# Will this change to a Trainium2 kernel pass its check?

The kernel runs 3 model parts in a row (gemma270, modernb, openelm) on the 8 cores of one Trainium2 chip. It is written with Tile and Bass and kept as a source tree under src/, which a build step joins into one file. The check builds it, runs it in the instruction-level simulator with the race detector on, and compares the outputs with a reference. The source before the change passes.

## The change

~~~diff
--- a/src/modernb/attend.py
+++ b/src/modernb/attend.py
@@ -65,11 +65,10 @@
     stage = lambda f, a: 0 <= a < PAIRS and f(a)
     with pipe.section(ACT.Exp):
         for k in range(PAIRS + 4):
-            stage(att.scores, k), stage(att.top, k)
-            stage(att.normalize, k - 1), stage(att.turn, k - 1)
-            stage(att.exponentials, k)
-            stage(att.copy, k - 1)
-            stage(att.mix, k - 2), stage(att.out, k - 2)
+            stage(att.scores, k), stage(att.turn, k - 2), stage(att.mix, k - 3)
+            stage(att.top, k), stage(att.exponentials, k)
+            stage(att.normalize, k - 1)
+            stage(att.copy, k - 2), stage(att.out, k - 3)
         back.run(lambda n: pipe.fill(att.s[2], 2, n))
     return pipe.anchors
 
--- a/src/schedule.py
+++ b/src/schedule.py
@@ -107,14 +107,14 @@
     return ffn, ex
 def modernb(core, before, ex):
     weights = o_plan.weights(core.ins)
-    core.stream.queue(weights[:3])
+    core.stream.queue(weights[:1])
     end = m_qkv.front(core)
     m_qkv.send(core, ex)
     ex.close()
     core.stream.release("m.w_k", "m.w_v", "m.w_q")
     keys_values = core.tile("m.keys"), core.tile("m.vals")
     core.stream.hold(*keys_values)
-    core.stream.queue([*o_plan.cache(core)[1:], *weights[3:]])
+    core.stream.queue([*weights[1:3], *o_plan.cache(core)[1:], *weights[3:]])
     with behind(core, *end):
         before.add(warm=False)
         for g in (A, B):
~~~

## Review

Which PSUM and SBUF tiles do scores, top, normalize, turn, exponentials, copy, mix and out use in the attention pipeline file, and how deep are they rotated?

~~~text
$ cat -n src/modernb/attend.py | sed -n '1,80p'
1	from src.common.arena import view
2	from src.common.hw import ACT, ALU, AX, BF16, F32, P
3	from src.common.matmul import cols
4	from src.common.pipe import Pipe
5	from src.modernb.config import KEY_TILES, PAIRS
6	from src.modernb.project import Back
7	SCORE_BANKS, TURN_BANKS, MIX_BANKS = (0, 1, 2), (3, 4), (5, 6)
8	HALVES = slice(0, 64), slice(64, 128)
9	class Attention:
10	    def __init__(self, pipe):
11	        core = pipe.core
12	        self.pipe, self.core, self.nc = pipe, core, core.nc
13	        self.s = [pipe.bank(b, [512]) for b in SCORE_BANKS]
14	        self.turned = [view(pipe.bank(b, [512], BF16), KEY_TILES, P) for b in TURN_BANKS]
15	        self.mixed = [core.arena.bank(b, [512]) for b in MIX_BANKS]
16	        for b, tile in zip(MIX_BANKS, self.mixed):
17	            pipe.adopt(tile, self.mix_halves(b - MIX_BANKS[0]))
18	        self.p = [core.tmp("probs", [P, 512], BF16) for _ in range(2)]
19	        self.pt = [core.tmp("turned", [P, KEY_TILES, P], BF16) for _ in range(2)]
20	        self.stats = core.tmp("m_stats", [P, 3, PAIRS], F32, 1)
21	        self.q, self.keys, self.vals, self.mask, self.out_tile, self.ident = (core.tile(t) for t in ("m.q", "m.keys", "m.vals", "m.mask", "m.mix", "ident"))
22	    def mix_halves(self, a):
23	        return tuple((MIX_BANKS[a % 2], half) for half in range(2))
24	    def stat(self, row, a):
25	        return self.stats[:, row, a : a + 1]
26	    def scores(self, a):
27	        def emit():
28	            out, pick = self.s[a % 3][:, 0:512], self.keys[:, :, a, :].rearrange("p r (j i) -> p j r i", i=16)
29	            self.nc.tensor.matmul(out, self.q[:, a].rearrange("p s n -> p (s n)"), pick, start=True, stop=False)
30	            return self.nc.tensor.matmul(out, self.ident[:], self.mask[:], start=False, stop=True)
31	        self.pipe.pe(emit, reads=[self.q, self.keys, self.mask, self.ident], banks=[SCORE_BANKS[a % 3]])
32	    def top(self, a):
33	        emit = lambda: self.nc.vector.tensor_reduce(self.stat(0, a), self.s[a % 3][:, 0:512], AX.X, ALU.max, negate=True)
34	        self.pipe.dve(emit, writes=[(self.stats, (0, a))], banks=[SCORE_BANKS[a % 3]])
35	    def exponentials(self, a):
36	        p = self.p[a % 2]
37	        emit = lambda: self.nc.scalar.activation(p[:], self.s[a % 3][:, 0:512], ACT.Exp, bias=self.stat(0, a), accum_out=self.stat(1, a))
38	        self.pipe.act(emit, reads=[(self.stats, (0, a))], writes=[p, (self.stats, (1, a))], banks=[SCORE_BANKS[a % 3]], single=False)
39	    def normalize(self, a):
40	        v, p = self.nc.vector, self.p[a % 2]
41	        self.pipe.dve(lambda: v.reciprocal(self.stat(2, a), self.stat(1, a)), reads=[(self.stats, (1, a))], writes=[(self.stats, (2, a))])
42	        self.pipe.dve(lambda: v.tensor_scalar(p[:], p[:], self.stat(2, a), None, ALU.mult), reads=[p, (self.stats, (2, a))], writes=[p])
43	    def turn(self, a):
44	        def emit():
45	            for j in range(KEY_TILES):
46	                done = self.nc.tensor.transpose(self.turned[a % 2][:, j, :], self.p[a % 2][:, cols(j)], self.ident[:])
47	            return done
48	        self.pipe.pe(emit, reads=[self.p[a % 2], self.ident], banks=[TURN_BANKS[a % 2]])
49	    def copy(self, a):
50	        step, op = (self.pipe.dve, self.nc.vector.tensor_copy) if a % 3 == 1 else (self.pipe.act, self.nc.scalar.copy)
51	        step(lambda: op(self.pt[a % 2][:], self.turned[a % 2]), writes=[self.pt[a % 2]], banks=[TURN_BANKS[a % 2]])
52	    def mix(self, a):
53	        def emit():
54	            for j in range(KEY_TILES):
55	                done = self.nc.tensor.matmul(self.mixed[a % 2][:, 0:P], self.vals[:, j, cols(a)], self.pt[a % 2][:, j, :], start=j == 0, stop=j == KEY_TILES - 1)
56	            return done
57	        self.pipe.pe(emit, reads=[self.vals, self.pt[a % 2]], banks=self.mix_halves(a))
58	    def out(self, a):
59	        for rows, step, op, bank in zip(HALVES, (self.pipe.act, self.pipe.dve), (self.nc.scalar.copy, self.nc.vector.tensor_copy), self.mix_halves(a)):
60	            step(lambda: op(self.out_tile[rows, a, :], self.mixed[a % 2][rows, rows]), writes=[(self.out_tile, (a, bank))], banks=[bank])
61	def attend(core):
62	    pipe = Pipe(core, "m.attend")
63	    att = Attention(pipe)
64	    back = Back(pipe, (att.s[0], 0), (att.s[1], 1))
65	    stage = lambda f, a: 0 <= a < PAIRS and f(a)
66	    with pipe.section(ACT.Exp):
67	        for k in range(PAIRS + 4):
68	            stage(att.scores, k), stage(att.top, k)
69	            stage(att.normalize, k - 1), stage(att.turn, k - 1)
70	            stage(att.exponentials, k)
71	            stage(att.copy, k - 1)
72	            stage(att.mix, k - 2), stage(att.out, k - 2)
73	        back.run(lambda n: pipe.fill(att.s[2], 2, n))
74	    return pipe.anchors
~~~

The lines show three score banks, two turn banks, two mix banks and two buffers each for probs and turned, with every step going through pipe.pe, pipe.dve or pipe.act. Nothing of the pipe helper has been printed besides its import in attend.py line 4. How does it record reads, writes and banks, and does it order a step against another step on the same tile?

~~~text
$ cat -n src/common/pipe.py | sed -n '1,80p'
1	from contextlib import contextmanager
2	from src.common.hw import BANK_BYTES, BANK_F32, F32, width
3	from src.common.order import after
4	PE, DVE, ACTE = "pe", "dve", "act"
5	class Pipe:
6	    def __init__(self, core, name):
7	        self.core, self.name = core, name
8	        nc = core.nc
9	        self.engines = {PE: nc.tensor, DVE: nc.vector, ACTE: nc.scalar}
10	        self.sem = {e: core.tc.alloc_semaphore(f"{name}_{e}") for e in self.engines}
11	        self.count = dict.fromkeys(self.engines, 0)
12	        self.seen = {e: dict.fromkeys(self.engines, 0) for e in self.engines}
13	        self.knew = {}
14	        self.parts = {}
15	        self.bank_users = {}
16	        self.bank_tiles = {}
17	        self.used = {}
18	        self.anchors = []
19	    def bank(self, first, shape, dtype=F32):
20	        tile = self.core.arena.bank(first, shape, dtype)
21	        size = width(dtype)
22	        for n in shape:
23	            size *= n
24	        return self.adopt(tile, range(first, first + -(-size // BANK_BYTES)))
25	    def adopt(self, tile, banks):
26	        for b in banks:
27	            self.bank_tiles.setdefault(b, []).append(tile)
28	        return tile
29	    @contextmanager
30	    def section(self, func=None, behind=()):
31	        core, done = self.core, {}
32	        with core.tc.tile_critical(name=self.name, done=done) as section:
33	            if func is not None:
34	                core.act.enter(section, func)
35	            yield
36	            for tile, steps in self.used.values():
37	                for e, n in steps.items():
38	                    done.setdefault((self.sem[e], n), []).append(tile)
39	            for e, n in self.count.items():
40	                if n:
41	                    done.setdefault((self.sem[e], n), [])
42	        after(core, section, *behind)
43	        nc = core.nc
44	        self.anchors = [nc.tensor.nop(), nc.vector.nop(), nc.scalar.nop()]
45	        for x in self.anchors:
46	            after(core, x, section)
47	    def cells(self, item):
48	        tile, part = item if isinstance(item, tuple) else (item, None)
49	        mine = self.parts.setdefault(id(tile), {})
50	        cell = mine.setdefault(part, [None, {}])
51	        return tile, cell, list(mine.values()) if part is None else [cell] + ([mine[None]] if None in mine else [])
52	    def needs(self, e, reads, writes, banks):
53	        out = {}
54	        def want(f, n):
55	            if n > self.seen[e][f]:
56	                out[f] = max(out.get(f, 0), n)
57	        for x in reads:
58	            for writer, _ in self.cells(x)[2]:
59	                if writer and (writer[0] != e or e != PE):
60	                    want(*writer)
61	        for x in writes:
62	            for writer, readers in self.cells(x)[2]:
63	                for f, n in [*([writer] if writer else []), *readers.items()]:
64	                    if f != e:
65	                        want(f, n)
66	        for b in banks:
67	            for f, n in self.bank_users.get(b, {}).items():
68	                if f != e:
69	                    want(f, n)
70	        covered = lambda f, n: any(g != f and self.knew[g, m].get(f, 0) >= n for g, m in out.items())
71	        return {f: n for f, n in out.items() if not covered(f, n)}
72	    def step(self, e, emit, reads=(), writes=(), banks=(), single=True):
73	        engine = self.engines[e]
74	        needs = sorted(self.needs(e, reads, writes, banks).items())
75	        for f, n in needs:
76	            for g, m in {**self.knew[f, n], f: n}.items():
77	                self.seen[e][g] = max(self.seen[e][g], m)
78	        carried = needs.pop() if needs and single and e != PE else None
79	        for f, n in needs:
80	            engine.wait_ge(self.sem[f], n)
~~~

Lines 52 to 80 look up the recorded writers, readers and bank users and want a semaphore count from a step emitted earlier. How does the remainder of step update those records, and what do fill and pe do?

~~~text
$ cat -n src/common/pipe.py | sed -n '80,115p'
80	            engine.wait_ge(self.sem[f], n)
81	        ins = emit()
82	        if carried:
83	            ins.wait_op(self.sem[carried[0]], carried[1], "sem-ge")
84	        ins.then_inc(self.sem[e], 1)
85	        n = self.count[e] = self.count[e] + 1
86	        self.knew[e, n] = {**self.seen[e], e: n}
87	        for x in reads:
88	            tile, cell, _ = self.cells(x)
89	            cell[1][e] = n
90	            self.used.setdefault(id(tile), (tile, {}))[1][e] = n
91	        for x in writes:
92	            tile, cell, cells = self.cells(x)
93	            for c in cells if not isinstance(x, tuple) else [cell]:
94	                c[0], c[1] = (e, n), {}
95	            self.used.setdefault(id(tile), (tile, {}))[1][e] = n
96	        for b in banks:
97	            self.bank_users[b] = {e: n}
98	            for tile in self.bank_tiles[b]:
99	                self.used.setdefault(id(tile), (tile, {}))[1][e] = n
100	        return ins
101	    def pe(self, emit, reads=(), banks=()):
102	        return self.step(PE, emit, reads, (), banks)
103	    def fill(self, tile, bank, n):
104	        zeros, ident, pe = self.core.warm.operand(), self.core.tile("ident"), self.core.nc.tensor
105	        def emit():
106	            for _ in range(n):
107	                done = pe.matmul(tile[:, 0:BANK_F32], ident[:], zeros[:], start=True, stop=True)
108	            return done
109	        self.pe(emit, reads=[zeros, ident], banks=[bank])
110	    def dve(self, emit, reads=(), writes=(), banks=(), **how):
111	        return self.step(DVE, emit, reads, writes, banks, **how)
112	    def act(self, emit, reads=(), writes=(), banks=(), **how):
113	        return self.step(ACTE, emit, reads, writes, banks, **how)
~~~

Lines 86 to 99 of pipe.py replace the writer and bank user after each step has waited for the ones on other engines before it. The pipe lines seen so far make waits from records, so the queue change in the schedule now needs its surroundings. What do the lines around modernb in src/schedule.py do before and after the queue calls?

~~~text
$ cat -n src/schedule.py | sed -n '60,139p'
60	    consts.unpack_tables(core)
61	    m_load.key_positions(core)
62	    m_load.to_columns(core)
63	    m_load.mask(core)
64	def gemma(core):
65	    ex = g_qkv.exchange(core, 0)
66	    g_qkv.fill_tables(core, g_qkv.tables(core, 0, "k"))
67	    g_qkv.keys_values(core, 0, A, ex)
68	    sent, matmul = g_qkv.keys_values(core, 0, B, ex)
69	    ex.close()
70	    core.stream.queue([*g_plan.weights(core.ins, 1), *m_plan.weights(core.ins), o_plan.cache(core)[0]])
71	    g_qkv.fill_tables(core, g_qkv.tables(core, 0, "q"))
72	    with behind(core, matmul), as_written(core, "PE"):
73	        _, turned = g_qkv.queries(core, 0, A)
74	        last = g_qkv.queries(core, 0, B)
75	    core.stream.release("g0.w_k", "g0.w_v", "g0.w_q")
76	    with behind(core, turned, sent):
77	        g_load.mask(core)
78	    with behind(core, *last, sent):
79	        late_gains(core)
80	        late_tables(core)
81	    return second_layer(core, *first_layer(core))
82	def first_layer(core):
83	    stretches.first(core)
84	    _, q = stretches.behind_a(core, 0, Ffn(core, 0, A), g_qkv.tables(core, 1))
85	    ex = g_qkv.exchange(core, 1)
86	    g_qkv.send(core, 1, A, ex)
87	    core.stream.release("g0.w_o")
88	    ffn = Ffn(core, 0, B, guests=lambda pipe: q.guests(pipe, [0]))
89	    core.stream.release(*g_plan.gated_weights(0))
90	    return ffn, ex
91	def second_layer(core, before, ex):
92	    _, q = stretches.behind_b(core, 1, before)
93	    g_qkv.send(core, 1, B, ex)
94	    ex.close()
95	    core.stream.hold(core.tile("g1.keysB"), core.tile("g1.valsB"))
96	    core.stream.release("g1.w_k", "g1.w_v", "g1.w_q")
97	    ffn = Ffn(core, 1, A, guests=lambda pipe: q.guests(pipe, [0, 1]))
98	    stretches.behind_a(core, 1, ffn)
99	    m_qkv.take(core, core.nc.gpsimd)
100	    for name in ("m.q", "o.q"):
101	        core.nc.gpsimd.memset(core.tile(name)[:], 0.0)
102	    ex = m_qkv.exchange(core)
103	    core.stream.release("g1.w_o")
104	    ffn = Ffn(core, 1, B)
105	    core.stream.release(*g_plan.gated_weights(1))
106	    stretches.last(core, ffn)
107	    return ffn, ex
108	def modernb(core, before, ex):
109	    weights = o_plan.weights(core.ins)
110	    core.stream.queue(weights[:3])
111	    end = m_qkv.front(core)
112	    m_qkv.send(core, ex)
113	    ex.close()
114	    core.stream.release("m.w_k", "m.w_v", "m.w_q")
115	    keys_values = core.tile("m.keys"), core.tile("m.vals")
116	    core.stream.hold(*keys_values)
117	    core.stream.queue([*o_plan.cache(core)[1:], *weights[3:]])
118	    with behind(core, *end):
119	        before.add(warm=False)
120	        for g in (A, B):
121	            g_output.rows(core, g, (0, 3))
122	        for n in range(5):
123	            o_cache.key_columns(core, n)
124	    core.stream.release("o.k_past")
125	    with behind(core, arrived(core, *keys_values)):
126	        g_output.send(core)
127	    m_attend.attend(core)
128	    core.stream.release("m.w_o")
129	    m_ffn.ffn(core)
130	    core.stream.release("m.w_gate", "m.w_up", "m.w_down")
131	def openelm(core):
132	    with behind(core, o_qkv.take(core)):
133	        o_cache.value_rows(core)
134	    core.stream.release("o.v_past")
135	    values = o_qkv.values(core, o_qkv.qkv(core))
136	    o_qkv.place(core)
137	    for copy in values:
138	        core.nc.scalar.copy(*copy)
139	    o_attend.attend(core)
~~~

The schedule queues slices of a list called weights that o_plan supplies. Where in src are queue, hold, release, stream and the weights and cache functions defined and used?

~~~text
$ grep -rnE 'stream\.|def (queue|hold|release|weights|cache)|class Stream' src
src/modernb/plan.py:30:def weights(ins):
src/schedule.py:42:    stream.aside(nc.scalar, "gains", gains[0], consts.gain_pieces(0, g_config.early_gains(core.ins)))
src/schedule.py:44:    stream.aside(nc.scalar, "late_gains", gains[1], consts.gain_pieces(18, rows))
src/schedule.py:47:        stream.aside(nc.gpsimd, name, *load)
src/schedule.py:49:    stream.queue([x, weights[0], turn, *weights[1:]])
src/schedule.py:70:    core.stream.queue([*g_plan.weights(core.ins, 1), *m_plan.weights(core.ins), o_plan.cache(core)[0]])
src/schedule.py:75:    core.stream.release("g0.w_k", "g0.w_v", "g0.w_q")
src/schedule.py:87:    core.stream.release("g0.w_o")
src/schedule.py:89:    core.stream.release(*g_plan.gated_weights(0))
src/schedule.py:95:    core.stream.hold(core.tile("g1.keysB"), core.tile("g1.valsB"))
src/schedule.py:96:    core.stream.release("g1.w_k", "g1.w_v", "g1.w_q")
src/schedule.py:103:    core.stream.release("g1.w_o")
src/schedule.py:105:    core.stream.release(*g_plan.gated_weights(1))
src/schedule.py:110:    core.stream.queue(weights[:3])
src/schedule.py:114:    core.stream.release("m.w_k", "m.w_v", "m.w_q")
src/schedule.py:116:    core.stream.hold(*keys_values)
src/schedule.py:117:    core.stream.queue([*o_plan.cache(core)[1:], *weights[3:]])
src/schedule.py:124:    core.stream.release("o.k_past")
src/schedule.py:128:    core.stream.release("m.w_o")
src/schedule.py:130:    core.stream.release("m.w_gate", "m.w_up", "m.w_down")
src/schedule.py:134:    core.stream.release("o.v_past")
src/common/stream.py:3:class Stream:
src/common/stream.py:32:    def queue(self, loads):
src/common/stream.py:35:    def release(self, *names):
src/common/stream.py:46:    def hold(self, *tiles):
src/gemma270/plan.py:45:def weights(ins, i):
src/openelm/plan.py:31:def cache(core):
src/openelm/plan.py:34:def weights(ins):
~~~

The grep placed the stream class in src/common/stream.py. How does queue place, order and start the loads, and what do hold and release do?

~~~text
$ cat -n src/common/stream.py | sed -n '1,80p'
1	RING = 6
2	ROW = 512
3	class Stream:
4	    def __init__(self, core):
5	        self.core = core
6	        self.tiles = {}
7	        self.sems = [core.tc.alloc_semaphore(f"load{i}") for i in range(RING)]
8	        self.count = 0
9	        self.held = []
10	        self.waiting, self.live = [], {}
11	    def aside(self, queue, name, tile, pieces):
12	        sem = self.core.tc.alloc_semaphore(name)
13	        with self.core.tc.tile_critical(name=name, done={(sem, 16 * len(pieces)): [tile]}):
14	            for place, src in pieces:
15	                queue.dma_start(out=tile[place], in_=src).then_inc(sem, 16)
16	    def into(self, tile, pieces):
17	        nc = self.core.nc
18	        pieces = [cut for place, src in pieces for cut in short_rows(tile[place], src)]
19	        sem = self.sems[self.count % RING]
20	        self.count += 1
21	        with self.core.tc.tile_critical(name=f"load{self.count}", done={(sem, 16 * len(pieces)): [tile, *self.held]}):
22	            if self.held:
23	                nc.sync.keepalive_nop([nc.sync.lower_ap(t[:]) for t in self.held])
24	                self.held = []
25	            for dst, src in pieces:
26	                nc.sync.dma_start(out=dst, in_=src).then_inc(sem, 16)
27	    def load(self, name, source, shape, parts=128):
28	        t = self.core.arena.chunk(name, shape, parts=parts)
29	        self.live[name] = self.core.arena.last_chunk
30	        self.into(t, source if isinstance(source, list) else [((slice(0, parts),), source)])
31	        self.tiles[name] = t
32	    def queue(self, loads):
33	        self.waiting += loads
34	        self.pump()
35	    def release(self, *names):
36	        for name in names:
37	            del self.live[name]
38	        self.pump()
39	    def pump(self):
40	        while self.waiting and (len(self.waiting[0]) == 2 or self.free(self.waiting[0][2])):
41	            x = self.waiting.pop(0)
42	            self.into(*x) if len(x) == 2 else self.load(*x)
43	    def free(self, shape):
44	        lo, hi = self.core.arena.next_chunk(shape)
45	        return all(hi <= a or b <= lo for a, b in self.live.values())
46	    def hold(self, *tiles):
47	        self.held += tiles
48	    def __getitem__(self, name):
49	        return self.tiles[name]
50	def short_rows(dst, src):
51	    n = src.shape[-1]
52	    if n < 2 * ROW:
53	        return [(dst, src)]
54	    at = lambda t, c: t[(*[slice(None)] * (len(t.shape) - 1), slice(c, min(c + ROW, n)))]
55	    return [(at(dst, c), at(src, c)) for c in range(0, n, ROW)]
56	def rows_of(ap, tiles):
57	    return ap.rearrange("(k p) n -> p k n", k=tiles)
~~~

The grep puts the OpenELM cache and weights functions in src/openelm/plan.py at lines 31 and 34. Which tiles do weights[0], weights[1], weights[2], the rest, and the cache list hold?

~~~text
$ cat -n src/openelm/plan.py | sed -n '1,60p'
1	from src.common import tokens
2	from src.common.arena import Buf
3	from src.common.hw import BF16, F32
4	from src.common.stream import rows_of
5	from src.openelm.config import ALL_SEQS, COUPLES, DIM_TILES, PAST, ROWS, SEQS
6	def buffers():
7	    return [
8	        Buf("o.keys", [COUPLES, PAST + 1], BF16, "o.cache", "o.att"),
9	        Buf("o.vals", [COUPLES, 8, 128], BF16, "o.qkv", "o.att", parts=120),
10	        Buf("o.x", [6, SEQS], F32, "o.qkv", "o.out"),
11	        Buf("o.h", [DIM_TILES, SEQS], BF16, "o.qkv", "o.qkv"),
12	        Buf("o.qk", [8, SEQS], BF16, "o.qkv", "o.att"),
13	        Buf("o.q", [COUPLES * ROWS], BF16, "g1.behindA", "o.att"),
14	        Buf("o.v", [256], BF16, "o.qkv", "o.att", parts=SEQS),
15	        Buf("o.p", [PAST + 1], BF16, "o.att", "o.att", parts=ROWS),
16	        Buf("o.pt", [8, ROWS], BF16, "o.att", "o.att", parts=120),
17	        Buf("o.pt_new", [ROWS], BF16, "o.att", "o.att", parts=SEQS),
18	        Buf("o.mix_x", [4, SEQS], BF16, "o.att", "o.out"),
19	        Buf("o.mix_y", [4, SEQS], BF16, "o.att", "o.out", parts=64),
20	        Buf("o.x2", [DIM_TILES * SEQS], F32, "o.out", "o.ffn"),
21	        Buf("o.h2", [DIM_TILES * SEQS], BF16, "o.out", "o.ffn"),
22	        Buf("o.x2_own", [DIM_TILES * ALL_SEQS], F32, "o.out", "o.ffn"),
23	        Buf("o.h2_all", [8, DIM_TILES * SEQS], BF16, "o.out", "o.ffn"),
24	        Buf("o.h2_cols", [DIM_TILES, ALL_SEQS], BF16, "o.ffn", "o.ffn"),
25	        Buf("o.hid", [4, ALL_SEQS], BF16, "o.ffn", "o.ffn"),
26	        Buf("o.part", [DIM_TILES * ALL_SEQS], BF16, "o.ffn", "end"),
27	        Buf("o.parts", [8, DIM_TILES * ALL_SEQS], BF16, "o.out", "end"),
28	        Buf("o.y", [DIM_TILES, ALL_SEQS], BF16, "end", "end"),
29	        Buf("o.y_rows", [1536], BF16, "end", "end", parts=ALL_SEQS),
30	    ]
31	def cache(core):
32	    own = lambda n: tokens.own(core, core.ins[f"openelm_{n}"].rearrange("(c r) k (p j) e -> r p c k (j e)", r=8, j=8))
33	    return [(f"o.{n}", [((slice(0, 120), c), own(n)[:, c]) for c in range(3)], [3, 3, 512], 120) for n in ("k_past", "v_past")]
34	def weights(ins):
35	    w = lambda name: ins[f"openelm_{name}"][:, :]
36	    heads = w("w_o").rearrange("(k g e) n -> k e g n", k=3, g=4)
37	    down = w("w_down")
38	    low, high = slice(0, 64), slice(64, 128)
39	    return [
40	        ("o.w_q", rows_of(w("w_q"), 12), [12, 768]),
41	        ("o.w_k", rows_of(w("w_k"), 12), [12, 192]),
42	        ("o.w_v", rows_of(w("w_v"), 12), [12, 192]),
43	        ("o.w_ox", [((low,), heads[0]), ((high,), heads[1])], [4, 1536]),
44	        ("o.w_oy", [((low,), heads[2])], [4, 1536]),
45	        ("o.w_gate", rows_of(w("w_gate"), 12), [12, 448]),
46	        ("o.w_up", rows_of(w("w_up"), 12), [12, 448]),
47	        ("o.w_down", [((slice(0, 128), slice(0, 3)), rows_of(down[0:384], 3)), ((low, 3), down[384:448])], [4, 1536]),
48	    ]
~~~

The weights list is w_q, w_k, w_v, then w_ox, w_oy, w_gate, w_up and w_down, and the second cache entry is v_past; both versions queue them in the same sequence. How does the chunk area give each load its bytes and when does it wrap?

~~~text
$ cat -n src/common/arena.py | sed -n '1,75p'
1	from src.common.hw import BANK_BYTES, BANK_F32, BF16, F32, P, width
2	SBUF_BYTES = 207 * 1024
3	SCRATCH_BYTES = 27 * 1024 + 512
4	class Buf:
5	    def __init__(self, name, shape, dtype, first, last, parts=P):
6	        self.name, self.shape, self.dtype, self.first, self.last, self.parts = name, list(shape), dtype, first, last, parts
7	        size = width(dtype)
8	        for n in shape:
9	            size *= n
10	        self.bytes = -(-size // 32) * 32
11	        self.offset = None
12	def lay_out(bufs, stages):
13	    order = {s: i for i, s in enumerate(stages)}
14	    top, done = 0, []
15	    for b in sorted(bufs, key=lambda b: -b.bytes):
16	        lo, hi = order[b.first], order[b.last]
17	        assert lo <= hi, b.name
18	        near = sorted((d for d in done if order[d.first] <= hi and order[d.last] >= lo), key=lambda d: d.offset)
19	        at = 0
20	        for d in near:
21	            if at + b.bytes <= d.offset:
22	                break
23	            at = max(at, d.offset + d.bytes)
24	        b.offset = at
25	        done.append(b)
26	        top = max(top, at + b.bytes)
27	    return top
28	class Arena:
29	    def __init__(self, tc, stack, bufs, stages):
30	        self.bufs = {b.name: b for b in bufs}
31	        assert len(self.bufs) == len(bufs)
32	        self.fixed = lay_out(bufs, stages)
33	        self.ring_bytes = (SBUF_BYTES - SCRATCH_BYTES - self.fixed) // 64 * 64
34	        assert self.ring_bytes > 0
35	        self.sbuf = stack.enter_context(tc.sbuf_pool(name="arena", bufs=1))
36	        self.psum = stack.enter_context(tc.psum_pool(name="banks", bufs=1))
37	        self.at = 0
38	        self.count = 0
39	        self.tiles = {}
40	    def tile(self, name):
41	        if name not in self.tiles:
42	            b = self.bufs[name]
43	            self.tiles[name] = self.sbuf.tile([b.parts, *b.shape], b.dtype, name=f"a_{b.name}", tag=f"a_{b.name}", offset=b.offset)
44	        return self.tiles[name]
45	    def chunk(self, name, shape, dtype=BF16, parts=P):
46	        at, self.at = self.last_chunk = self.next_chunk(shape, dtype)
47	        return self.sbuf.tile([parts, *shape], dtype, name=f"w_{name}", tag=f"w_{name}", offset=self.fixed + at)
48	    def next_chunk(self, shape, dtype=BF16):
49	        size = width(dtype)
50	        for n in shape:
51	            size *= n
52	        size = -(-size // 64) * 64
53	        at = self.at if self.at + size <= self.ring_bytes else 0
54	        return at, at + size
55	    def bank(self, first, shape, dtype=F32, parts=P):
56	        size = width(dtype)
57	        for n in shape:
58	            size *= n
59	        banks = -(-size // BANK_BYTES)
60	        assert first + banks <= 8
61	        self.count += 1
62	        whole = self.psum.tile([P, banks * BANK_F32 * 4 // width(dtype)], dtype, name=f"b{first}_{self.count}", tag=f"b{first}_{self.count}", offset=first * BANK_BYTES)
63	        return whole
64	def view(tile, *dims, parts=P, start=0):
65	    n = 1
66	    for d in dims:
67	        n *= d
68	    flat = tile[0:parts, start : start + n]
69	    if len(dims) == 1:
70	        return flat
71	    names = "abcd"[: len(dims)]
72	    return flat.rearrange(f"p ({' '.join(names)}) -> p {' '.join(names)}", **dict(zip(names, dims)))
~~~

The chunk area begins after the fixed buffers and the stages list sets lifetimes. What do the remaining lines of src/schedule.py set for stages, buffers and the first loads?

~~~text
$ cat -n src/schedule.py | sed -n '1,60p'
1	from src.common import consts, core as core_module
2	from src.common.arena import Arena, Buf
3	from src.common.exchange import arrived
4	from src.common.hw import BF16, F32
5	from src.common.order import as_written, behind
6	from src.common.stream import Stream
7	from src.gemma270 import config as g_config, load as g_load, output as g_output, plan as g_plan, qkv as g_qkv, stretches
8	from src.gemma270.config import A, B
9	from src.gemma270.ffn import Ffn
10	from src.modernb import attend as m_attend, config as m_config, ffn as m_ffn, load as m_load, plan as m_plan, qkv as m_qkv
11	from src.openelm import attend as o_attend, cache as o_cache, config as o_config, ffn as o_ffn, output as o_output, plan as o_plan, project as o_project, qkv as o_qkv
12	STAGES = ["load"] + g_plan.STAGES[:2] + ["late"] + g_plan.STAGES[2:]
13	STAGES += ["o.cache", "m.qkv", "m.att", "m.out", "m.ffn", "o.qkv", "o.att", "o.out", "o.ffn", "end"]
14	def buffers():
15	    shared = [
16	        Buf("tables", [132], F32, "load", "late"),
17	        Buf("gain_rows", [128], BF16, "load", "load", parts=18),
18	        Buf("gain_rows2", [128], BF16, "load", "late", parts=70),
19	        Buf("gains", [88], F32, "load", "end"),
20	        Buf("ident", [128], BF16, "load", "end"),
21	        Buf("ones", [128], BF16, "load", "end"),
22	        Buf("zeros", [512], BF16, "load", "end"),
23	        Buf("head_ones", [128], BF16, "load", "end"),
24	        Buf("turn", [128], BF16, "late", "end"),
25	        Buf("owner", [4], BF16, "late", "end"),
26	        Buf("mine", [8], F32, "load", "end"),
27	        Buf("where", [2], F32, "load", "late"),
28	        Buf("eps", [8], F32, "load", "end"),
29	    ]
30	    return shared + g_plan.buffers() + m_plan.buffers() + o_plan.buffers()
31	def scale_gains(core, parts):
32	    g = core.tile("gains")
33	    for first, count, scale, shift in parts:
34	        consts.affine(core, g[:, first : first + count], g[:, first : first + count], scale, shift)
35	def begin(core):
36	    core.act.want("Exp")
37	    consts.make(core)
38	    g_load.key_positions(core)
39	    x, turn = g_load.loads(core)
40	    stream, nc = core.stream, core.nc
41	    gains = core.tile("gain_rows"), core.tile("gain_rows2")
42	    stream.aside(nc.scalar, "gains", gains[0], consts.gain_pieces(0, g_config.early_gains(core.ins)))
43	    rows = g_config.late_gains(core.ins) + m_config.gain_rows(core.ins) + o_config.gain_rows(core.ins)
44	    stream.aside(nc.scalar, "late_gains", gains[1], consts.gain_pieces(18, rows))
45	    consts.where(core)
46	    for name, load in (("angles", m_load.loads(core)), ("tables", consts.table_load(core)), ("mine", consts.mine_load(core))):
47	        stream.aside(nc.gpsimd, name, *load)
48	    weights = g_plan.weights(core.ins, 0)
49	    stream.queue([x, weights[0], turn, *weights[1:]])
50	    g_load.x_to_columns(core)
51	    consts.gain_columns(core, gains[0], 0, 18)
52	    root = 640.0**0.5
53	    scale_gains(core, [(g_config.G_A, 10, root, root), (g_config.G_KN, 4, 16.0, 0.0)])
54	    g_load.turns_to_columns(core)
55	def late_gains(core):
56	    consts.gain_columns(core, core.tile("gain_rows2"), 18, 88)
57	    root = 640.0**0.5
58	    scale_gains(core, [(g_config.G_A2, 30, root, root), (m_config.G_A, 24, 768.0**0.5, 0.0), (o_config.G_M, 12, 1536.0**0.5, 0.0), (o_config.G_KN, 1, 8.0, 0.0)])
59	def late_tables(core):
60	    consts.unpack_tables(core)
~~~

The queue order and so the chunk addresses follow the same sequence, but the pump time of o.w_k and o.w_v moves behind the hold. Stream.hold makes the next load wait on, and list as done, the tiles m.keys and m.vals, so the hold may now fall on o.w_k instead of o.v_past. The schedule calls m_qkv.front, send and exchange around the moved loads. What does front read?

~~~text
$ cat -n src/modernb/qkv.py | sed -n '1,80p'
1	from src.common.exchange import Exchange
2	from src.common.hw import ACT, ALU, BF16, F32, P
3	from src.common.matmul import cols, project
4	from src.common.pipe import Pipe
5	from src.modernb.config import DIM_TILES, G_A, TOKENS
6	from src.modernb.norm import LayerNorm
7	HALF = DIM_TILES // 2
8	PART = [P, HALF, TOKENS]
9	def exchange(core):
10	    return Exchange(core, [core.tile("m.keys"), core.tile("m.vals")], 2)
11	def take(core, engine):
12	    src = core.tile("g.xA")[:].rearrange("p k (i s) -> p k i s", s=2)[:, :, :, 1]
13	    dst = core.tile("m.x")[:, :, 0:32]
14	    engine.tensor_copy(dst[:, 0:5, :], src)
15	    engine.tensor_copy(dst[:, 5, :], src[:, 0, :])
16	class Turned:
17	    def __init__(self, pipe, weight, scale, plain, rotated):
18	        core = pipe.core
19	        self.pipe, self.core, self.nc, self.weight, self.scale = pipe, core, core.nc, weight, scale
20	        self.h, self.turn, self.cos, self.sin = core.tile("m.h"), core.tile("turn"), core.tile("m.cos"), core.tile("m.sin")
21	        self.plain, self.rotated = plain, rotated
22	        self.raw = core.tmp("m_raw", [P, DIM_TILES, TOKENS], BF16)
23	    def view(self, place, half):
24	        n = HALF * TOKENS
25	        return place[0][:, n * half : n * half + n]
26	    def project(self, half):
27	        def emit():
28	            for o in range(HALF):
29	                out = self.view(self.plain, half).rearrange("p (k n) -> p k n", n=TOKENS)[:, o, :]
30	                done = project(self.core, out, self.weight, cols(HALF * half + o), self.h, DIM_TILES)
31	            return done
32	        self.pipe.pe(emit, reads=[self.h, self.weight], banks=[self.plain[1]])
33	    def copy(self, half):
34	        raw = self.raw[:, HALF * half : HALF * half + HALF, :].rearrange("p k n -> p (k n)")
35	        emit = lambda: self.nc.scalar.activation(raw, self.view(self.plain, half), ACT.Copy, scale=self.scale)
36	        self.pipe.act(emit, writes=[(self.raw, half)], banks=[self.plain[1]])
37	    def rotate(self, half):
38	        raw = self.raw[:, HALF * half : HALF * half + HALF, :].rearrange("p k n -> p (k n)")
39	        emit = lambda: self.nc.tensor.matmul(self.view(self.rotated, half), self.turn[:], raw, start=True, stop=True)
40	        self.pipe.pe(emit, reads=[(self.raw, half), self.turn], banks=[self.rotated[1]])
41	    def products(self, half, a, b):
42	        v, spread = self.nc.vector, lambda t: t[:].unsqueeze(1).to_broadcast(PART)
43	        raw = self.raw[:, HALF * half : HALF * half + HALF, :]
44	        self.pipe.dve(lambda: v.tensor_tensor(a[:], raw, spread(self.cos), ALU.mult), reads=[(self.raw, half), self.cos], writes=[a])
45	        x = self.view(self.rotated, half).rearrange("p (k n) -> p k n", n=TOKENS)
46	        self.pipe.dve(lambda: v.tensor_tensor(b[:], x, spread(self.sin), ALU.mult), reads=[self.sin], writes=[b], banks=[self.rotated[1]])
47	class Front:
48	    def __init__(self, core):
49	        self.core, self.nc = core, core.nc
50	        pipe = self.pipe = Pipe(core, "m.front")
51	        self.banks = {b: pipe.bank(b, [512]) for b in (0, 1, 3, 4, 5, 6, 7)}
52	        place = lambda b: (self.banks[b], b)
53	        self.k, self.v, self.q, self.h, x = (core.tile("m." + t) for t in ("k", "v", "q", "h", "x"))
54	        self.norm = LayerNorm(pipe, self.h, x, x, G_A, place(6))
55	        self.keys = Turned(pipe, core.stream["m.w_k"], 1.0, place(5), place(3))
56	        self.queries = Turned(pipe, core.stream["m.w_q"], 0.125, place(4), place(7))
57	        self.a, self.b = [core.tmp("m_a", PART, F32, 2) for _ in range(2)], [core.tmp("m_b", PART, F32, 2) for _ in range(2)]
58	    def key(self, half):
59	        a, b, k = self.a[half], self.b[half], self.k[:, HALF * half : HALF * half + HALF, :]
60	        self.keys.products(half, a, b)
61	        self.pipe.dve(lambda: self.nc.vector.tensor_tensor(k, a[:], b[:], ALU.add), reads=[a, b], writes=[(self.k, half)])
62	    def query(self, half):
63	        a, b = self.a[half], self.b[half]
64	        self.queries.products(half, a, b)
65	        def emit():
66	            for head in range(2):
67	                rows = slice(64 * head, 64 * head + 64)
68	                done = self.nc.vector.tensor_tensor(self.q[rows, HALF * half : HALF * half + HALF, head, :], a[rows], b[rows], ALU.add)
69	            return done
70	        self.pipe.dve(emit, reads=[a, b], writes=[(self.q, half)], single=False)
71	    def value(self, half):
72	        weight, bank = self.core.stream["m.w_v"], half
73	        ps, out = self.banks[bank][0:TOKENS, 0:384], slice(384 * half, 384 * half + 384)
74	        def emit():
75	            for d in range(DIM_TILES):
76	                done = self.nc.tensor.matmul(ps, self.h[:, d, :], weight[:, d, out], start=d == 0, stop=d == DIM_TILES - 1)
77	            return done
78	        self.pipe.pe(emit, reads=[self.h, weight], banks=[bank])
79	        self.pipe.act(lambda: self.nc.scalar.copy(self.v[:, out], ps), writes=[(self.v, half)], banks=[bank])
80	    def run(self):
~~~

Lines 1 to 79 of modernb/qkv.py show the front reading m.w_k, m.w_q and m.w_v. What does send emit?

~~~text
$ cat -n src/modernb/qkv.py | sed -n '80,125p'
80	    def run(self):
81	        keys, queries, norm, fill = self.keys, self.queries, self.norm, lambda n: self.pipe.fill(self.banks[0], 0, n)
82	        with self.pipe.section(ACT.Exp):
83	            norm.run(fill)
84	            for half in range(2):
85	                keys.project(half)
86	                keys.copy(half)
87	            keys.rotate(0)
88	            self.key(0)
89	            queries.project(0)
90	            queries.copy(0)
91	            keys.rotate(1)
92	            self.key(1)
93	            queries.project(1)
94	            queries.copy(1)
95	            queries.rotate(0)
96	            self.query(0)
97	            self.value(0)
98	            queries.rotate(1)
99	            self.query(1)
100	            self.value(1)
101	        return self.pipe.anchors
102	def front(core):
103	    return Front(core).run()
104	def send(core, ex):
105	    k, v, keys, vals = (core.tile("m." + t) for t in ("k", "v", "keys", "vals"))
106	    ex.gather(keys[:].rearrange("p r k n -> p r (k n)"), k[:].rearrange("p k n -> p (k n)"), "R p f -> S p R f", keys)
107	    ex.gather(vals[:], v[:], "R (j i) e -> S (R i) j e", vals, i=16)
~~~

With the two loads queued behind the hold, the keepalive may now stand ahead of o.w_k and o.w_v, so readers of these two matter. Where does src read the OpenELM weights and the two cache tiles?

~~~text
$ grep -rnE 'stream\[|\"o\.w_|o\.w_|v_past|k_past' src
src/modernb/project.py:13:        weight = self.core.stream["m.w_o"]
src/modernb/qkv.py:55:        self.keys = Turned(pipe, core.stream["m.w_k"], 1.0, place(5), place(3))
src/modernb/qkv.py:56:        self.queries = Turned(pipe, core.stream["m.w_q"], 0.125, place(4), place(7))
src/modernb/qkv.py:72:        weight, bank = self.core.stream["m.w_v"], half
src/schedule.py:124:    core.stream.release("o.k_past")
src/schedule.py:134:    core.stream.release("o.v_past")
src/gemma270/project.py:88:        self.second_gain, self.weight = G_M + 5 * i, self.core.stream[s + "w_o"]
src/gemma270/qkv.py:46:        self.weights = core.stream[s + "w_k"], core.stream[s + "w_v"]
src/gemma270/qkv.py:110:        self.weight, self.tables = core.stream[s + "w_q"], (core.tile(s + "qc"), core.tile(s + "qs"))
src/gemma270/qkv.py:164:                done = project(core, ps[:, a, e, :], core.stream[s + "w_q"], cols(2 * (first + a) + e), h, DIM_TILES)
src/openelm/project.py:17:    groups = [(ps[:, o, :], w["o.w_ox"][:, g, cols(o)], mx[:, g, :]) for o in range(DIM_TILES) for g in range(4)]
src/openelm/project.py:18:    together(core, groups + [(ps[:, o, :], w["o.w_oy"][0:64, g, cols(o)], my[:, g, :]) for o in range(DIM_TILES) for g in range(4)])
src/openelm/plan.py:33:    return [(f"o.{n}", [((slice(0, 120), c), own(n)[:, c]) for c in range(3)], [3, 3, 512], 120) for n in ("k_past", "v_past")]
src/openelm/plan.py:40:        ("o.w_q", rows_of(w("w_q"), 12), [12, 768]),
src/openelm/plan.py:41:        ("o.w_k", rows_of(w("w_k"), 12), [12, 192]),
src/openelm/plan.py:42:        ("o.w_v", rows_of(w("w_v"), 12), [12, 192]),
src/openelm/plan.py:43:        ("o.w_ox", [((low,), heads[0]), ((high,), heads[1])], [4, 1536]),
src/openelm/plan.py:44:        ("o.w_oy", [((low,), heads[2])], [4, 1536]),
src/openelm/plan.py:45:        ("o.w_gate", rows_of(w("w_gate"), 12), [12, 448]),
src/openelm/plan.py:46:        ("o.w_up", rows_of(w("w_up"), 12), [12, 448]),
src/openelm/plan.py:47:        ("o.w_down", [((slice(0, 128), slice(0, 3)), rows_of(down[0:384], 3)), ((low, 3), down[384:448])], [4, 1536]),
src/openelm/ffn.py:15:    gate, up, down = w["o.w_gate"], w["o.w_up"], w["o.w_down"]
src/openelm/cache.py:8:    nc, past, keys = core.nc, core.stream["o.k_past"], core.tile("o.keys")
src/openelm/cache.py:17:    past, vals = core.stream["o.v_past"], core.tile("o.vals")
src/openelm/qkv.py:33:        chain(core, ps[:, t, :], [(w["o.w_q"][:, d, cols(t)], acts[d]) for d in range(DIM_TILES)])
src/openelm/qkv.py:34:    chain(core, ps[:, 6, :], [(w["o.w_k"][:, d, 0:128], acts[d]) for d in range(DIM_TILES)])
src/openelm/qkv.py:35:    chain(core, ps[0:64, 7, :], [(w["o.w_k"][:, d, 128:192], acts[d]) for d in range(DIM_TILES)])
src/openelm/qkv.py:57:        chain(core, vs[0:SEQS, 0:192], [(h[:, d, :], core.stream["o.w_v"][:, d, :]) for d in range(DIM_TILES)])
~~~

The exact chunk size was not summed. Does the changed kernel pass?

## Verdict

1. The change delays turn, copy, mix and out by one iteration in attend.py, and queues o.w_k and o.w_v after the hold on m.keys and m.vals.
2. Probs (two buffers): exponentials(k) overwrites p[k%2], read last by turn(k-2). That turn is emitted earlier in iteration k, so pipe.py lines 61 to 65 make ACT wait for PE.
3. Turned buffers: copy(a) runs at a+2 and mix(a-2) at a+1, so the same lines find that reader. Turn, score and mix banks have their previous users emitted earlier, and lines 66 to 69 wait for them.
4. Every pipe wait names a count already emitted, so the waits inside the section form no cycle. The last out falls at k=PAIRS+2 and the loop reaches PAIRS+3.
5. Loads keep the order w_q, w_k, w_v, v_past, w_ox. chunk depends on that order, and live is equal after line 117, so addresses and load semaphores stay the same. The exact ring size was not summed.
6. The weightiest risk is the keepalive, now likely before o.w_k. The arrival of m.keys needs m.k, made from m weights queued earlier; o.w_k and o.w_v are read in openelm/qkv.py. No cycle follows. stream.py line 21 lists the held tiles under that load's full count.
7. No hazard should fire; the result is likely a pass.

Forecast: passes.

## The check

~~~text
tile_stack_gemma270_modernb_openelm.py: 46 modules, 2294 lines
Relative error of output 0 in the simulator: 5.278e-03
Relative error of output 1 in the simulator: 6.064e-03
Relative error of output 2 in the simulator: 6.653e-03
1 passed
~~~

## What the pass rests on

The changed kernel passed, with relative errors of 5.278e-03, 6.064e-03 and 6.653e-03. The wait that weighs most is the one of exponentials on the turn two pairs earlier. Do the docs say whether the race detector compares order by semaphores or by simulated time?

~~~text
$ grep -rnE '[Rr]ace detector|RaceCondition|happens-before|vector clock' docs
(library or docs, not printed)
~~~

The docs lines found did not settle whether the detector uses simulated time. The patch takes p out of the writes that exponentials declares, and nothing else. Does the detector report ACT overwriting probs against the PE transposes?

Safety rests on the PE wait of exponentials(k) before it overwrites p[k%2], which turn(k-2) reads in the same iteration since the change. Needs finds that reader through the declared write of p. The wait on DVE from normalize(k-2) stays covered by top(k), which DVE runs later. The top(k) chain proves scores(k) done, and scores(k) stands before turn(k-2) on PE, so no other wait orders the transposes. For k=2 ACT should overwrite p[0] unordered with the transposes of turn(0).

~~~diff
--- a/src/modernb/attend.py
+++ b/src/modernb/attend.py
@@ -35,7 +35,7 @@
     def exponentials(self, a):
         p = self.p[a % 2]
         emit = lambda: self.nc.scalar.activation(p[:], self.s[a % 3][:, 0:512], ACT.Exp, bias=self.stat(0, a), accum_out=self.stat(1, a))
-        self.pipe.act(emit, reads=[(self.stats, (0, a))], writes=[p, (self.stats, (1, a))], banks=[SCORE_BANKS[a % 3]], single=False)
+        self.pipe.act(emit, reads=[(self.stats, (0, a))], writes=[(self.stats, (1, a))], banks=[SCORE_BANKS[a % 3]], single=False)
     def normalize(self, a):
         v, p = self.nc.vector, self.p[a % 2]
         self.pipe.dve(lambda: v.reciprocal(self.stat(2, a), self.stat(1, a)), reads=[(self.stats, (1, a))], writes=[(self.stats, (2, a))])
~~~

Likely a data race: the build should pass, and the race detector should raise RaceCondition for probs in m.attend, between the ACT exponential of pair 2 or later and a PE transpose two pairs earlier.

~~~text
tile_stack_gemma270_modernb_openelm.py: 46 modules, 2294 lines
E   concourse.bass_interp.WorkerRaceCondition: Worker process crashed during simulation: 1 (exit code 1), 2 (exit code 1), 3 (exit code 1), 4 (exit code 1), 5 (exit code 1), 6 (exit code 1), 7 (exit code 1), 8 (exit code 1)
E   Worker 1 raised bass_rust.RaceCondition: Single-core race (core 0)
E   WRITE(probs_3894) without proper synchronization with prior op READ(probs_3894) which is PE instruction #2193, but this WRITE is only synchronized with PE instructions through #2192.
E   Prior Instruction I-3925 :  PE Matmult wait:S[Activation_88]>=35 out=[dt.bfloat16@b3_79_3890_set:[[1024, 128], [1, 128]]] in=[dt.bfloat16@a_ident_108_set:[[128, 128], [1, 128]], dt.bfloat16@probs_3894_set:[[512, 128], [1, 128]]] start_tensor_calc=True stop_tensor_calc=True is_transpose=True tile_size=(128, 128) tile_position=(0, 0)  layer=timed_kernel
E   Current Instruction I-3931 : ACT Activation wait:S[m.attend_dve]>=5 out=[dt.bfloat16@probs_3894_set:[[512, 128], [1, 512]], dt.float32@m_stats_3898_set+8:[[18, 128], [1, 1]]] in=[dt.float32@b2_78_3889_set:[[512, 128], [1, 512]], dt.float32@m_stats_3898_set+2:[[18, 128], [1, 1]], 1, 0] func=ActivationFunctionType.Exp  update:S[m.attend_act]++1 layer=timed_kernel
E   Prior READ AP: PhysicalAccessPattern(ap=[[512, 128], [1, 128]], offset=0, dtype=dt.bfloat16, dynamic_ap_info=None, memref='probs_3894', memsetref='probs_3894_set', shape_register=None, bass_ap=None)
E   Current WRITE AP: PhysicalAccessPattern(ap=[[512, 128], [1, 512]], offset=0, dtype=dt.bfloat16, dynamic_ap_info=None, memref='probs_3894', memsetref='probs_3894_set', shape_register=None, bass_ap=None)
E   Shadow view of prior READ:418
E   Shadow view of current WRITE:415
E   Prior Instruction Traceback:
E     File "test_sim_stack_gemma270_modernb_openelm.py", line 1161, in test_tile_stack_gemma270_modernb_openelm
E       _rtest()
E     File "test_sim_stack_gemma270_modernb_openelm.py", line 867, in test_tile_stack_gemma270_modernb_openelm
E       _ret = tile_stack_gemma270_modernb_openelm_kernel(tc, ins, outs)
E     File "src/main.py:12, in tile_stack_gemma270_modernb_openelm_kernel
E       schedule__run(tc, stack, ins, outs)
E     File "src/schedule.py:149, in schedule__run
E       schedule__modernb(core, *schedule__gemma(core))
E     File "src/schedule.py:127, in schedule__modernb
E       modernb_attend__attend(core)
E     File "src/modernb/attend.py:68, in modernb_attend__attend
E       stage(att.scores, k), stage(att.turn, k - 2), stage(att.mix, k - 3)
E     File "src/modernb/attend.py:65, in <lambda>
E       stage = lambda f, a: 0 <= a < modernb_config__PAIRS and f(a)
E     File "src/modernb/attend.py:48, in turn
E       self.pipe.pe(emit, reads=[self.p[a % 2], self.ident], banks=[modernb_attend__TURN_BANKS[a % 2]])
E     File "src/common/pipe.py:102, in pe
E       return self.step(common_pipe__PE, emit, reads, (), banks)
E     File "src/common/pipe.py:81, in step
E       ins = emit()
E     File "src/modernb/attend.py:46, in emit
E       done = self.nc.tensor.transpose(self.turned[a % 2][:, j, :], self.p[a % 2][:, common_matmul__cols(j)], self.ident[:])
E   Current Instruction Traceback:
E     File "test_sim_stack_gemma270_modernb_openelm.py", line 1161, in test_tile_stack_gemma270_modernb_openelm
E       _rtest()
E     File "test_sim_stack_gemma270_modernb_openelm.py", line 867, in test_tile_stack_gemma270_modernb_openelm
E       _ret = tile_stack_gemma270_modernb_openelm_kernel(tc, ins, outs)
E     File "src/main.py:12, in tile_stack_gemma270_modernb_openelm_kernel
E       schedule__run(tc, stack, ins, outs)
E     File "src/schedule.py:149, in schedule__run
...
E     File "src/modernb/attend.py:37, in <lambda>
E       emit = lambda: self.nc.scalar.activation(p[:], self.s[a % 3][:, 0:512], common_hw__ACT.Exp, bias=self.stat(0, a), accum_out=self.stat(1, a))
E   caused by RuntimeError: in instruction I-3931: OpDebugInfo(OpDebugInfoData { op_name: None, tensorizer_id: None, filename: Some("tile_stack_gemma270_modernb_openelm.py"), lineno: Some(1547), bass_funcname: Some("modernb_attend__Attention.exponentials.<locals>.<lambda>"), kernel_name: Some("test_tile_stack_gemma270_modernb_openelm:timed_kernel"), 
E   (The other workers' errors are in this exception's `raised`, and on stderr.)
1 failed
~~~

## Why

In src/modernb/attend.py the change emits turn(k-2) between scores(k) and exponentials(k), which overwrites the same probs buffer, p[k%2]. Because exponentials declares that write, needs() in src/common/pipe.py finds the transposes as readers, and step() makes ACT wait for their PE count. With p removed from the declaration, the detector raised RaceCondition on probs_3894: the ACT write, waiting for m.attend_dve at 5, was ordered only behind PE instructions through #2192, while the transpose was #2193. The runs do not isolate the move of o.w_k and o.w_v in src/schedule.py, present in both. In these runs the reordered loop raced without the declared overwrite; the version that passed and the source before the change both declare it, and both emit turn(k-2) before exponentials(k).

Read before the verdict: src/modernb/attend.py:1-80, src/common/pipe.py:1-80, src/common/pipe.py:80-115, src/schedule.py:60-139, src/common/stream.py:1-80, src/openelm/plan.py:1-60, src/common/arena.py:1-75, src/schedule.py:1-60, src/modernb/qkv.py:1-80, src/modernb/qkv.py:80-125.
